# Will this change to a Trainium2 kernel pass its check?

The kernel runs 3 model parts in a row (whispe, codegen350, persimmon) on the 8 cores of one Trainium2 chip. It is written with Tile and Bass and kept as a source tree under src/, which a build step joins into one file. The check builds it, runs it in the instruction-level simulator with the race detector on, and compares the outputs with a reference. The source before the change passes.

## The change

~~~diff
--- a/src/common/softmax.py
+++ b/src/common/softmax.py
@@ -14,7 +14,7 @@
 class Pipeline:
     def __init__(self, env, pool, scores, turns, p, pt):
         self.env, self.pool = env, pool
-        self.scores, self.turns, self.p, self.pt, self.n = scores, turns, p, pt, 0
+        self.scores, self.turns, self.p, self.pt, self.n, self.due = scores, turns, p, pt, 0, []
     def score(self, u):
         nc, c = self.env.nc, self.env.consts
         u.s = self.scores.take([P, u.keys], F32)
@@ -45,7 +45,11 @@
         if self.n % 2:
             nc.scalar.copy(u.pt[:], turned[:])
         else:
-            nc.vector.tensor_copy(u.pt[:], turned[:])
+            self.due.append((u.pt, turned))
+    def copy_due(self):
+        for out, src in self.due:
+            self.env.nc.vector.tensor_copy(out[:], src[:])
+        self.due = []
     def mix(self, u):
         for rt in range(u.tiles):
             self.env.nc.tensor.matmul(u.out()[u.e, :], u.v[:, rt, u.e], u.pt[:, rt, :], start=rt == 0, stop=rt == u.tiles - 1)
@@ -58,6 +62,7 @@
                 self._warm(warm, i)
             if 0 <= i + 1 < n:
                 self.exp(units[i + 1])
+            self.copy_due()
             if 0 <= i < n:
                 self.divide(units[i])
             for u in late:
~~~

## Review

The change defers the even-numbered vector copies of the turned tile into u.pt until copy_due runs in a later turn of the loop. How does the whole of src/common/softmax.py order exp, divide, turn and mix, and where does the late loop stand?

~~~text
$ cat -n src/common/softmax.py | sed -n '1,80p'
1	from src.common.env import ACT, ALU, AXIS, BF16, F32, P
2	CHUNK = 512
3	def place_queries(env, layer, tokens):
4	    out = []
5	    for h in range(2):
6	        out.append(env.arena.place(f"{layer}.q{h}", [P, tokens], BF16))
7	        env.nc.gpsimd.memset(out[h][(1 - h) * P // 2 : (2 - h) * P // 2, :], 0.0)
8	    return out
9	class Unit:
10	    def __init__(self, q, k, v, head, head_dim, qt, keys, causal, out, urgent=False):
11	        self.q, self.k, self.v, self.qt, self.keys, self.causal, self.out, self.urgent = q, k, v, qt, keys, causal, out, urgent
12	        self.e = slice(head * head_dim, (head + 1) * head_dim)
13	        self.tiles = keys // P
14	class Pipeline:
15	    def __init__(self, env, pool, scores, turns, p, pt):
16	        self.env, self.pool = env, pool
17	        self.scores, self.turns, self.p, self.pt, self.n = scores, turns, p, pt, 0
18	    def score(self, u):
19	        nc, c = self.env.nc, self.env.consts
20	        u.s = self.scores.take([P, u.keys], F32)
21	        for a in range(0, u.keys, CHUNK):
22	            z = min(u.keys, a + CHUNK)
23	            last = u.causal and z == u.keys
24	            nc.tensor.matmul(u.s[:, a:z], u.q[:, u.qt * P : (u.qt + 1) * P], u.k[:, a:z], start=True, stop=not last, skip_group_check=u.causal)
25	        if u.causal:
26	            nc.tensor.matmul(u.s[:, u.keys - P :], c.ident[:], c.mask[:], start=False, stop=True, skip_group_check=True)
27	    def exp(self, u):
28	        nc = self.env.nc
29	        low, total, inv = (self.pool.tile([P, 1], F32, name=f"sm_{n}", bufs=3) for n in ("low", "sum", "inv"))
30	        nc.vector.reduce_max(low[:], u.s[:], axis=AXIS.X, negate=True)
31	        u.p = self.p.take([P, u.keys], BF16)
32	        nc.scalar.activation(u.p[:], u.s[:], ACT.Exp, bias=low[:], accum_out=total[:])
33	        u.total, u.inv = total, inv
34	    def divide(self, u):
35	        nc = self.env.nc
36	        nc.vector.reciprocal(u.inv[:], u.total[:])
37	        nc.gpsimd.tensor_scalar(u.p[:], u.p[:], u.inv[:], 1.0, op0=ALU.mult, op1=ALU.mult)
38	    def turn(self, u):
39	        nc = self.env.nc
40	        turned = self.turns.take([P, u.tiles, P], BF16)
41	        for rt in range(u.tiles):
42	            nc.tensor.transpose(turned[:, rt, :], u.p[:, rt * P : (rt + 1) * P], self.env.consts.ident[:])
43	        u.pt = self.pt.take([P, u.tiles, P], BF16)
44	        self.n += 1
45	        if self.n % 2:
46	            nc.scalar.copy(u.pt[:], turned[:])
47	        else:
48	            nc.vector.tensor_copy(u.pt[:], turned[:])
49	    def mix(self, u):
50	        for rt in range(u.tiles):
51	            self.env.nc.tensor.matmul(u.out()[u.e, :], u.v[:, rt, u.e], u.pt[:, rt, :], start=rt == 0, stop=rt == u.tiles - 1)
52	    def run(self, units, after, warm=None):
53	        n, late = len(units), []
54	        for i in range(-2, n + 2):
55	            if i + 2 < n:
56	                self.score(units[i + 2])
57	            if i < 1:
58	                self._warm(warm, i)
59	            if 0 <= i + 1 < n:
60	                self.exp(units[i + 1])
61	            if 0 <= i < n:
62	                self.divide(units[i])
63	            for u in late:
64	                after(u)
65	            late = []
66	            if 0 <= i - 1 < n:
67	                self.turn(units[i - 1])
68	            if 0 <= i - 2:
69	                self.mix(units[i - 2])
70	                late = [units[i - 2]]
71	            if late and (late[0].urgent or i == n + 1):
72	                after(late.pop())
73	            if i > 0:
74	                self._warm(warm, i)
75	            yield i
76	    def _warm(self, warm, i):
77	        self.env.consts.warm(self.env, (warm or {}).get(i, 0), self.turns.next())
~~~

Lines 73 to 77 put _warm on turns.next() between turn and the later copy_due. Hazards: warm or another user of that bank overwrites turned before its copy; u.pt slot reuse; copy behind reduce_max on vector; units left in due at the end. Where are Banks and warm defined?

~~~text
$ grep -rnE 'class Banks|class Ring|def next|def take|def warm|warm\(|warm=|Banks\(|Ring\(|\.run\(' src
src/schedule.py:28:        env.consts.warm(env, 26)
src/schedule.py:47:    warm(env, 2)
src/schedule.py:64:    warm(env, 3)
src/schedule.py:81:    env.consts.warm(env, 8, 5)
src/schedule.py:86:    env.consts.warm(env, 3, 5)
src/schedule.py:111:    drain(project.run(1))
src/schedule.py:114:    keys = project.run(0, False)
src/schedule.py:132:    env.consts.warm(env, 3, 7)
src/schedule.py:134:    env.consts.warm(env, 3, 7)
src/schedule.py:155:    env.consts.warm(env, 3, 7)
src/schedule.py:157:    env.consts.warm(env, 6, 7)
src/common/arena.py:41:class Banks:
src/common/arena.py:44:    def next(self):
src/common/arena.py:46:    def take(self, shape, dtype):
src/common/arena.py:50:class Ring:
src/common/arena.py:53:    def take(self, shape, dtype):
src/common/stream.py:9:    def take(self, n):
src/common/consts.py:19:    def warm(self, env, n, bank=7):
src/common/softmax.py:52:    def run(self, units, after, warm=None):
src/common/softmax.py:58:                self._warm(warm, i)
src/common/softmax.py:74:                self._warm(warm, i)
src/common/softmax.py:76:    def _warm(self, warm, i):
src/common/softmax.py:77:        self.env.consts.warm(self.env, (warm or {}).get(i, 0), self.turns.next())
src/whispe/norm_in.py:9:        self.banks = Banks(env.arena, range(4), "turn")
src/whispe/norm_in.py:25:    def turn(self, third, warm=0):
src/whispe/norm_in.py:29:            env.consts.warm(env, warm)
src/whispe/mlp.py:9:    return hidden(env, Banks(env.arena, banks, "w_up"), st.w_up, lambda kt: env.exchange.inbox.h[b][:, :, kt, :], C.HT, gelu)
src/whispe/mlp.py:15:    Hot(env, f"w_up{b}", (0, 1), (env.nc.scalar,)).run(jobs, [st.w_up, src], [st.hid[b], st.b_up])
src/whispe/mlp.py:18:    yield from Partial(env, Banks(env.arena, banks, "w_dn"), part, C.KT, ("dve", "act")).add(terms, True, True)
src/whispe/attention.py:7:    rings = (Ring(a, [f"w.{n}{i}" for i in range(k)]) for n, k in (("p", 4), ("pt", 3)))
src/whispe/attention.py:8:    pipe = Pipeline(env, pool, Banks(a, (0, 2), "w_s"), Banks(a, (4,), "w_t"), *rings)
src/whispe/attention.py:26:    return pipe.run(units, after, {-1: 3, 0: 5, **{i: 1 for i in range(1, 13)}})
src/whispe/qkv.py:7:        self.banks = Banks(env.arena, (4, 5, 6, 7), "qkv")
src/persimmon/mlp.py:14:    hot.run(jobs, [st.w_up, src], [st.b_up, *pos], Second(env, "p_up", nc.vector, square, [st.hid, *pos]))
src/persimmon/mlp.py:27:    hot.run([job(c) for c in range(2)], [st.hid, st.w_down], [part])
src/persimmon/finish.py:9:def take_residual(env, st):
src/persimmon/finish.py:19:    def take(self, half):
src/codegen350/mlp.py:11:    return hidden(env, Banks(env.arena, (0, 1), "c_up"), st.w_up, lambda kt: env.exchange.inbox.h[b][:, :, kt, :], C.HT, gelu)
src/codegen350/mlp.py:17:    Hot(env, f"c_up{b}", (0, 1), (env.nc.scalar,)).run(jobs, [st.w_up, src], [st.hid, st.bias])
src/codegen350/mlp.py:21:        self.sum = Partial(env, Banks(env.arena, (4, 5, 6, 7), "c_dn"), part, C.KT, ("dve", "act"))
(44 lines in all)
~~~

The grep named src/common/arena.py lines 41 to 53 as defining Banks and Ring. How are banks and rows placed, and do take and next allocate new tiles or reuse one address?

~~~text
$ cat -n src/common/arena.py | sed -n '1,80p'
1	from concourse import mybir
2	BANK, FLOAT32 = 2048, mybir.dt.float32
3	BLOCKS = range(3)
4	def _row(base, *items):
5	    out = {}
6	    for name, size in items:
7	        out[name] = (base, size)
8	        base += size
9	    return out
10	def _end(row):
11	    return max(a + n for a, n in row.values())
12	_W1 = _row(0, ("w.w_k", 2048), ("w.w_q", 2048), ("w.w_v", 2048), ("w.w_o", 16384), ("w.w_up", 8192), ("w.w_down", 8192))
13	_W2 = _row(_end(_W1), ("c.w_kqv", 6144), ("c.w_o", 2048), ("c.w_up", 8192), ("c.w_down", 8192))
14	_W3 = _row(_end(_W2), ("p.w_up", 32768), ("p.w_down", 32768))
15	_HID = _row(0, *[(f"w.hid{b}", 2048) for b in BLOCKS])
16	_P_ACT = _row(_W1["w.w_o"][0], ("p.hid", 4096), ("p.xn_own", 512), ("p.twice", 1024))
17	_IN = _row(_end(_W3), ("in.mix0", 1024), ("in.mix1", 512), *[(f"in.h{b}", 4096) for b in BLOCKS], *[(f"in.parts{b}", 4096) for b in BLOCKS], ("in.cols", 1024))
18	_FRONT = _row(_end(_IN), *[(f"w.x{t}", 2048) for t in range(6)], ("w.q0", 1536), ("w.q1", 1536), ("w.k", 1536), ("w.v", 1536), ("w.h", 12288))
19	_SOFT = _row(_end(_IN), *[(f"w.p{i}", 1536) for i in range(4)], *[(f"w.pt{i}", 1536) for i in BLOCKS])
20	_C_ACT = _row(_end(_IN), ("c.h_own", 1024), ("c.resid", 2048), ("c.q0", 1024), ("c.q1", 1024), ("c.k", 1024), ("c.v", 1024), ("c.mix", 1024), ("c.hid", 4096),
21	              *[(f"c.p{i}", 1024) for i in range(2)], *[(f"c.pt{i}", 1024) for i in range(2)], ("c.y1", 1024))
22	_TABLES = _row(_FRONT["w.h"][0], ("c.wide", 2048))
23	_PART = _row(_FRONT["w.h"][0], ("part0", 4096), ("part1", 4096), ("w.rows", 2048), ("c.rows", 2048))
24	_P_PART = _row(_PART["part0"][0], ("part00", 2048), ("part01", 2048), ("part10", 2048), ("part11", 2048))
25	_BACK = _row(_end(_FRONT), ("w.mix0", 1024), ("w.mix1", 512), ("w.x1", 3072), *[(f"w.h2_own{b}", 512) for b in BLOCKS], ("w.y0", 1536), ("w.own", 2048))
26	_P_BACK = _row(_end(_FRONT), ("p.x_flat", 1024), ("p.y2", 1024), ("p.pos0", 1024), ("p.pos1", 1024))
27	PLAN = {**_W1, **_W2, **_W3, **_HID, **_P_ACT, **_IN, **_FRONT, **_SOFT, **_C_ACT, **_TABLES, **_PART, **_P_PART, **_BACK, **_P_BACK}
28	class Arena:
29	    def __init__(self, env, stack):
30	        self.sbuf = stack.enter_context(env.tc.tile_pool(name="arena", bufs=1))
31	        self.psum = stack.enter_context(env.tc.psum_pool(name="banks", bufs=1))
32	    def place(self, name, shape, dtype):
33	        at, size = PLAN[name]
34	        n = {"bfloat16": 2, "float32": 4}[dtype.name]
35	        for d in shape[1:]:
36	            n *= d
37	        assert n <= size, (name, n, size)
38	        return self.sbuf.tile(list(shape), dtype, name=name.replace(".", "_"), offset=at)
39	    def bank(self, first, shape, dtype, name):
40	        return self.psum.tile(list(shape), dtype, name=name, tag=f"bank{first}_{name}", offset=first * BANK)
41	class Banks:
42	    def __init__(self, arena, firsts, name):
43	        self.arena, self.firsts, self.name, self.n = arena, firsts, name, 0
44	    def next(self):
45	        return self.firsts[self.n % len(self.firsts)]
46	    def take(self, shape, dtype):
47	        first = self.next()
48	        self.n += 1
49	        return self.arena.bank(first, shape, dtype, self.name)
50	class Ring:
51	    def __init__(self, arena, names):
52	        self.arena, self.names, self.n = arena, names, 0
53	    def take(self, shape, dtype):
54	        self.n += 1
55	        return self.arena.place(self.names[(self.n - 1) % len(self.names)], shape, dtype)
~~~

The grep named src/whispe/attention.py line 8 with turns on bank 4. Which units, rings, warm counts and neighbours does that pipeline have?

~~~text
$ cat -n src/whispe/attention.py | sed -n '1,70p'
1	from src.common.arena import Banks, Ring
2	from src.common.env import ALU, F32, P
3	from src.common.softmax import Pipeline, Unit
4	from src.whispe import config as C
5	def attention(env, st, pool, order):
6	    a, nc, box = env.arena, env.nc, env.exchange.inbox
7	    rings = (Ring(a, [f"w.{n}{i}" for i in range(k)]) for n, k in (("p", 4), ("pt", 3)))
8	    pipe = Pipeline(env, pool, Banks(a, (0, 2), "w_s"), Banks(a, (4,), "w_t"), *rings)
9	    units, banks, left = [], {}, [4, 2]
10	    for qt in order:
11	        for h in range(C.HEADS_HERE):
12	            units.append(Unit(st.q[h], st.k, st.v, h, C.HEAD_DIM, qt, C.TOKENS, False, lambda qt=qt: mixed(qt), h and qt in (order[3], order[-1])))
13	    def mixed(qt):
14	        if qt not in banks:
15	            banks[qt] = a.bank(6, [P, P], F32, "w_m")
16	        return banks[qt]
17	    def after(u):
18	        if u.e.start == 0:
19	            return
20	        g, b, first = u.qt // 4, u.qt // 2 % 2, u.qt % 2 * 4
21	        out, src = st.mix[g][:, first : first + 4, b * C.BLOCK : (b + 1) * C.BLOCK], mixed(u.qt)[:].rearrange("p (s i) -> p s i", s=4)
22	        nc.vector.tensor_scalar(out, src, st.cols.col("b_v"), None, op0=ALU.add)
23	        left[g] -= 1
24	        if not left[g]:
25	            env.exchange.scatter(box.mix[g][:], st.mix[g][:].rearrange("p s i -> p (s i)"))
26	    return pipe.run(units, after, {-1: 3, 0: 5, **{i: 1 for i in range(1, 13)}})
~~~

The arena lines place turns as a tile per take at one bank, and whispe line 26 gives warm counts of 1 for i from 1 to 12. What memory does Consts.warm write at the bank it receives, and through which tile or raw address?

~~~text
$ cat -n src/common/consts.py | sed -n '1,60p'
1	from concourse.masks import make_causal_mask, make_identity
2	from src.common.env import ALU, BF16, F32, P
3	MASKED = -1e30
4	class Consts:
5	    def __init__(self, env, pool):
6	        nc, self.pool = env.nc, pool
7	        self.ident = pool.tile([P, P], BF16, name="ident")
8	        make_identity(nc, self.ident[:])
9	        self.mask = pool.tile([P, P], BF16, name="causal")
10	        make_causal_mask(nc, self.mask[:], mask_val=MASKED)
11	        self.ones = pool.tile([P, P], BF16, name="ones")
12	        nc.vector.memset(self.ones[:], 1.0)
13	        self.zeros = pool.tile([P, 512], BF16, name="zeros")
14	        nc.vector.memset(self.zeros[:], 0.0)
15	        self.spare, self.one = (pool.tile([P, 1], F32, name=n) for n in ("spare", "one"))
16	        nc.vector.memset(self.one[:], 1.0)
17	        self.minus_half = pool.tile([P, 4], F32, name="minus_half")
18	        nc.vector.memset(self.minus_half[:], -0.5)
19	    def warm(self, env, n, bank=7):
20	        ps = env.arena.bank(bank, [P, 512], F32, "warm") if n else None
21	        for _ in range(n):
22	            env.nc.tensor.matmul(ps[:], self.zeros[:, :P], self.zeros[:], start=True, stop=True)
23	    def table(self, env, func):
24	        env.nc.scalar.activation(self.spare[:], self.minus_half[:, :1], func, scale=0.0, bias=self.one[:])
25	    def probe(self, env, ap, bank=7):
26	        ps = env.arena.bank(bank, [P, ap.shape[1]], F32, "probe")
27	        return env.nc.tensor.matmul(ps[:], self.ident[:], ap, start=True, stop=True)
28	def make_pair_swap(env, pool, ident, heads, head_dim, rotated):
29	    nc = env.nc
30	    swap = pool.tile([P, P], BF16, name="pair_swap")
31	    nc.vector.memset(swap[:], 0.0)
32	    for h in range(heads):
33	        span = slice(h * head_dim, h * head_dim + rotated)
34	        src = ident[:, span].rearrange("p (j two) -> p j two", two=2)
35	        dst = swap[:, span].rearrange("p (j two) -> p j two", two=2)
36	        nc.vector.tensor_copy(dst[:, :, 1], src[:, :, 0])
37	        nc.vector.tensor_scalar(dst[:, :, 0], src[:, :, 1], -1.0, None, op0=ALU.mult)
38	    return swap
~~~

The earlier grep showed schedule.py lines 81 to 157 with warm on banks 5 and 7. How does the schedule drive the attention generator, and who runs between its yields?

~~~text
$ cat -n src/schedule.py | sed -n '1,80p'
1	from src.codegen350 import attention as c_attention
2	from src.codegen350 import mlp as c_mlp
3	from src.codegen350 import norm_in as c_norm
4	from src.codegen350 import qkv as c_qkv
5	from src.codegen350 import setup as c_setup
6	from src.common.env import ACT, BF16, P, RANKS
7	from src.common.exchange import Exchange
8	from src.common.order import chain, drain, play, weave
9	from src.common.stream import Stream
10	from src.common.vectors import BiasRows
11	from src.persimmon import finish as p_finish
12	from src.persimmon import mlp as p_mlp
13	from src.persimmon import norm_in as p_norm
14	from src.persimmon import setup as p_setup
15	from src.whispe import attention as w_attention
16	from src.whispe import merge as w_merge
17	from src.whispe import mlp as w_mlp
18	from src.whispe import norm_in as w_norm
19	from src.whispe import qkv as w_qkv
20	from src.whispe import setup as w_setup
21	def run(env, stack, const, pool):
22	    env.stream, env.bias = Stream(env), BiasRows(env, const, 1024)
23	    w, c, p = w_setup.load(env, const), c_setup.load_small(env, const), p_setup.load_small(env, const)
24	    c_setup.load(env, c)
25	    env.exchange = Exchange(env, stack, 28)
26	    w_setup.place(env, w)
27	    with env.tc.manual_schedule():
28	        env.consts.warm(env, 26)
29	        att = whispe_front(env, const, pool, w)
30	        w_setup.place_hidden(env, w)
31	        whispe_attention(env, const, pool, w, c, p, att)
32	        whispe_mlp(env, const, pool, w, c, p)
33	        down = codegen(env, const, pool, w, c, p)
34	        persimmon(env, w, c, p, down)
35	def part(env, n):
36	    return env.arena.place(f"part{n % 2}", [P, RANKS, 256], BF16)
37	def whispe_front(env, const, pool, w):
38	    norm, project, warm = w_norm.NormIn(env, w, pool), w_qkv.Project(env, w), env.consts.warm
39	    w_setup.turn_gains(env, w, const)
40	    norm.moments(0)
41	    norm.normalize(0)
42	    norm.moments(1)
43	    norm.normalize(1)
44	    for tt in (2, 3, 4):
45	        norm.moments(tt)
46	    norm.turn(0, 2)
47	    warm(env, 2)
48	    norm.affine(0)
49	    w_setup.turn(env, w, const)
50	    norm.normalize(2)
51	    norm.normalize(3)
52	    norm.moments(5)
53	    project.turned("k", 0)
54	    project.turned("q", 0)
55	    project.values(0)
56	    norm.turn(1, 2)
57	    norm.affine(1)
58	    norm.normalize(4)
59	    norm.normalize(5)
60	    project.turned("k", 1)
61	    project.turned("q", 1)
62	    project.values(1)
63	    norm.turn(2, 2)
64	    warm(env, 3)
65	    norm.affine(2)
66	    project.turned("k", 2)
67	    att = w_attention.attention(env, w, pool, (2, 3, 0, 1, 4, 5))
68	    play(att)
69	    project.values(2)
70	    project.turned("q", 2)
71	    return att
72	def whispe_attention(env, const, pool, w, c, p, att):
73	    fold = w_setup.fold(env, w, const)
74	    play((att, 3))
75	    for _ in range(5):
76	        play(att, fold)
77	    play((att, 4))
78	    c_setup.widen(env, c)
79	    merge = w_merge.merge(env, w, pool, 0)
80	    play(merge, (att, 2), (fold, 3))
~~~

The second half of schedule.py is unread. Which work is interleaved with the attention turns there?

~~~text
$ cat -n src/schedule.py | sed -n '81,160p'
81	    env.consts.warm(env, 8, 5)
82	    drain(fold, merge, att)
83	    c_setup.turn(env, c, const)
84	    p_setup.turn(env, p, const)
85	    env.consts.table(env, ACT.Gelu_apprx_tanh)
86	    env.consts.warm(env, 3, 5)
87	def whispe_mlp(env, const, pool, w, c, p):
88	    p_setup.load(env, p, "w_up", env.consts.probe(env, env.exchange.inbox.h[1][:, 0, 0, :]))
89	    w_mlp.up_hot(env, w, 1)
90	    fold = c_setup.fold(env, c, const)
91	    for _ in w_mlp.up(env, w, 0):
92	        play((fold, 3))
93	    merge = w_merge.merge(env, w, pool, 1)
94	    play(merge)
95	    for b in (1, 0):
96	        for _ in w_mlp.down(env, w, b, part(env, 1 - b)):
97	            play((fold, 2), merge)
98	    drain(merge, fold)
99	    c_setup.place(env, c)
100	    up, p_fold = w_mlp.up(env, w, 2), p_setup.fold(env, p, const)
101	    play((p_fold, 2), (up, 4))
102	    w_mlp.finish(env, w, 1, 6)
103	    norm = {b: c_norm.norm_in(env, c, pool, w.y0, b, (4, 7)[b]) for b in (1, 0)}
104	    play((p_fold, 1), norm[1], (p_fold, 2), norm[1], p_fold)
105	    drain(norm[1])
106	    w_mlp.finish(env, w, 0, 5)
107	    play(norm[0], p_fold, norm[0], p_fold)
108	    drain(norm[0], p_fold, w_mlp.down(env, w, 2, part(env, 0)))
109	def codegen(env, const, pool, w, c, p):
110	    project = c_qkv.Project(env, c, pool)
111	    drain(project.run(1))
112	    c_mlp.up_hot(env, c, 1)
113	    env.consts.table(env, ACT.Exp)
114	    keys = project.run(0, False)
115	    play(keys)
116	    p_setup.load(env, p, "w_down", project.last)
117	    drain(keys, p_setup.scale(env, p))
118	    down = [c_mlp.Down(env, c, b, part(env, b)) for b in (0, 1)]
119	    weave(c_attention.attention(env, c, pool, (1,)), down[1].mlp())
120	    drain(down[1].attention())
121	    add = p_setup.add(env, p)
122	    queries, att = project.queries(0), c_attention.attention(env, c, pool, (0,))
123	    play(queries, add)
124	    drain(queries)
125	    play((att, 3), add, att, add)
126	    drain(att)
127	    c_mlp.finish(env, c, 1, 2)
128	    p_setup.place(env, p)
129	    y1 = c.y1[:, :, 32:64]
130	    norm = p_norm.norm_in(env, p, pool, y1, 3)
131	    play(norm)
132	    env.consts.warm(env, 3, 7)
133	    play(norm)
134	    env.consts.warm(env, 3, 7)
135	    drain(norm)
136	    p_finish.send_residual(env, p, y1)
137	    drain(c_mlp.up(env, c, 0), add)
138	    w_mlp.finish(env, w, 2, 2)
139	    w_mlp.rows_out(env, w, 1)
140	    return down[0]
141	def persimmon(env, w, c, p, down):
142	    p_mlp.up(env, p)
143	    drain(down.mlp(), down.attention())
144	    p_finish.take_residual(env, p)
145	    for half in range(2):
146	        p_mlp.down(env, p, 0, half)
147	    c_mlp.finish(env, c, 0, 6)
148	    c_mlp.rows_out(env, c, 7)
149	    finish = [p_finish.Finish(env, p, tt, 2 + tt) for tt in range(2)]
150	    p_mlp.down(env, p, 1, 0)
151	    for half in range(2):
152	        finish[0].take(half)
153	    p_mlp.down(env, p, 1, 1)
154	    finish[0].send()
155	    env.consts.warm(env, 3, 7)
156	    finish[1].take(0)
157	    env.consts.warm(env, 6, 7)
158	    finish[1].take(1)
159	    finish[1].send()
~~~

A turned tile and the warm tile share one bank, so the rule for reusing an offset decides. What do the docs pages say of offsets, release and overlapping tiles?

~~~text
$ grep -rnE 'offset=|overlap|released|release' docs
(library or docs, not printed)
~~~

consts.py lines 19 to 22 write [P, 512] float32 at the given bank through a new tile, so in whispe it lies on bank 4 over turned. docs 02-tile.md lines 29 to 61 were pointed to: what happens to a read of a tile after another tile on its bytes has been written?

~~~text
$ cat -n docs/trainium-docs/programming-models/02-tile.md | sed -n '26,100p'
(library or docs, not printed)
~~~

02-tile.md lines 48 to 66 say a first write waits for the last use of older tiles on its bytes; schedule.py plays other stages between the att turns. Hazards: (A) warm over turned against the later copy, (B) a cycle by DVE work queued between. Where do the docs say how manual_schedule orders instructions?

~~~text
$ grep -rnE 'manual_schedule|Deadlock' docs
(library or docs, not printed)
~~~

schedule.py line 80 plays merge before two att turns and line 82 drains it. For hazard B, which PE and vector instructions does src/whispe/merge.py hold?

~~~text
$ cat -n src/whispe/merge.py | sed -n '1,50p'
1	from src.common.env import ACT, ALU, BF16, F32, P
2	from src.common.norms import norm_columns
3	from src.whispe import config as C
4	def merge(env, st, pool, g):
5	    nc, box = env.nc, env.exchange.inbox
6	    first, last = C.GROUPS[g]
7	    own = slice(first, last)
8	    y = env.arena.bank(7, [P, C.KT, last - first], F32, "w_y")
9	    for ct in range(C.KT):
10	        nc.tensor.matmul(y[:, ct, :], st.own[:, ct * P : (ct + 1) * P], env.consts.ident[: C.OWN, own], start=ct == 0, stop=False, skip_group_check=True)
11	    for ct in range(C.KT):
12	        env.bias.onto_features("w.b_o", y[:, ct, :], ct, False)
13	    yield
14	    for ct in range(C.KT):
15	        for r in range(C.KT):
16	            nc.tensor.matmul(y[:, ct, :], st.w_o[:, r, ct * P : (ct + 1) * P], box.mix[g][:, r, :], start=False, stop=r == C.KT - 1, skip_group_check=True)
17	    near = pool.tile([P, C.KT, last - first], BF16, name="x1_near", bufs=1)
18	    nc.vector.tensor_copy(near[:], y[:])
19	    nc.scalar.copy(st.x1[:, :, own], y[:])
20	    sums = env.arena.bank(5, [P, 2, last - first], F32, "w_ln")
21	    blocks = {f - first: f // C.BLOCK for f in range(first, last, C.BLOCK)}
22	    outs = {f: st.h2_own[b][:] for f, b in reversed(blocks.items())}
23	    def sent(f):
24	        b = blocks[f]
25	        env.exchange.gather(box.h[b][:].rearrange("p r k i -> p r (k i)"), st.h2_own[b][:].rearrange("p k i -> p (k i)"))
26	    bias = st.cols.col("b_down").unsqueeze(2).broadcast_to([P, C.KT, last - first])
27	    yield from norm_columns(env, pool, sums, outs, st.x1[:, :, own], near[:], C.EPS, sent, ACT.Gelu_apprx_tanh if g else ACT.Exp)
28	    nc.gpsimd.tensor_tensor(st.x1[:, :, own], st.x1[:, :, own], bias, op=ALU.add)
~~~

merge.py lines 14 to 18 put matmuls and then a vector copy after its first yield, which line 82 of schedule.py drains before att. The grep pointed to 02-tile.md lines 184 to 206: does Tile keep the written order while holding a slot until the last use written later?

~~~text
$ cat -n docs/trainium-docs/programming-models/02-tile.md | sed -n '182,212p'
(library or docs, not printed)
~~~

Docs: written order is kept per engine while slots wait for last use. schedule.py line 27 has manual_schedule() without engines. The merge route closes the cycle alone. Does the check stop with a cycle of waits?

## Verdict

1. Even-numbered vector copies of turned into u.pt move from turn to copy_due in the next iteration.
2. Before, the copy was written before _warm(i) (softmax.py lines 48, 74). consts.py lines 20 to 22 write bank 4 through a new tile over whispe's turned (arena.py line 40, attention.py line 8). The documented rule makes that first write wait for turned's last use, now the later copy.
3. schedule.py line 27 fixes the written order of each engine. The att plays in lines 68 to 80 are 1 + 3 + 5 + 4 + 2 = 15, so i runs from -2 to 12. At i = 12 unit 11 is turned, self.n is 12, its copy is due, and warm is 1 (attention.py line 26).
4. Line 82 drains merge before att. merge.py line 16 puts matmuls on PE after that warm; line 18 puts a vector copy that reads them ahead of the due copy. Warm waits for the due copy, which stands behind line 18, which waits for matmuls behind warm: a cycle.
5. Closed: reduce_max ahead of copy_due reads scores written before warm; mix follows copy_due; the range ends at n + 1, so nothing stays due. The next turned tile is taken after copy_due.
6. Still open: whether Tile reports a stale read first, weighed less than the cycle in 4.

Forecast: deadlock.

## The check

~~~text
tile_stack_whispe_codegen350_persimmon.py: 33 modules, 1282 lines
E   concourse.bass_interp.DeadlockException: Deadlock detected!
E   Tile warm_997 (needed by I-998, InstMatmult from src/common/consts.py:22) is waiting for a slot of tag 'bank4_warm' of pool 'banks' (bufs=1); live tiles on the bytes of that tag's free slots: w_t_982.
E   If tiles on the same bytes must be live at the same time, give one of them other bytes, for example with offset= or a larger ring window.
Core 0 deadlocked waiting for tile slot warm_997 (space=PSUM, bytes=262144, tag=Some("bank4_warm_banks_105")) in I-998
(cores stuck: [0]; every core's waits and its program are in check.log)
1 failed
~~~

## Finding the cause

The output names warm_997 waiting at consts.py line 22 for a bank that w_t_982 holds. Which instruction does the release of w_t_982 wait for, and what stands ahead of it on the vector engine?

~~~text
$ grep -rnE 'w_t_982|warm_997|softmax.py|blocked|DVE' check.log
382:Core 0, ins I-1119, InstTensorCopy from src/common/softmax.py:51 deadlocked waiting for instruction I-1115, InstTensorTensor from src/common/norms.py:38 to start in instruction I-1119
383:Core 0, ins I-1120, InstMatmult from src/common/softmax.py:55 deadlocked waiting for instruction I-1119, InstTensorCopy from src/common/softmax.py:51 to complete in instruction I-1120
384:Core 0, ins I-1120, InstMatmult from src/common/softmax.py:55 deadlocked waiting for instruction I-1104, InstMatmult from src/common/norms.py:30 to start in instruction I-1120
385:Core 0, ins I-1121, InstMatmult from src/common/softmax.py:55 deadlocked waiting for instruction I-1119, InstTensorCopy from src/common/softmax.py:51 to complete in instruction I-1121
386:Core 0, ins I-1121, InstMatmult from src/common/softmax.py:55 deadlocked waiting for instruction I-1120, InstMatmult from src/common/softmax.py:55 to start in instruction I-1121
387:Core 0, ins I-1122, InstMatmult from src/common/softmax.py:55 deadlocked waiting for instruction I-1119, InstTensorCopy from src/common/softmax.py:51 to complete in instruction I-1122
388:Core 0, ins I-1122, InstMatmult from src/common/softmax.py:55 deadlocked waiting for instruction I-1121, InstMatmult from src/common/softmax.py:55 to start in instruction I-1122
389:Core 0, ins I-1123, InstMatmult from src/common/softmax.py:55 deadlocked waiting for instruction I-1119, InstTensorCopy from src/common/softmax.py:51 to complete in instruction I-1123
390:Core 0, ins I-1123, InstMatmult from src/common/softmax.py:55 deadlocked waiting for instruction I-1122, InstMatmult from src/common/softmax.py:55 to start in instruction I-1123
391:Core 0, ins I-1124, InstMatmult from src/common/softmax.py:55 deadlocked waiting for instruction I-1119, InstTensorCopy from src/common/softmax.py:51 to complete in instruction I-1124
392:Core 0, ins I-1124, InstMatmult from src/common/softmax.py:55 deadlocked waiting for instruction I-1123, InstMatmult from src/common/softmax.py:55 to start in instruction I-1124
393:Core 0, ins I-1125, InstMatmult from src/common/softmax.py:55 deadlocked waiting for instruction I-1119, InstTensorCopy from src/common/softmax.py:51 to complete in instruction I-1125
394:Core 0, ins I-1125, InstMatmult from src/common/softmax.py:55 deadlocked waiting for instruction I-1124, InstMatmult from src/common/softmax.py:55 to start in instruction I-1125
395:Core 0, ins I-1126, InstTensorScalarPtr from src/whispe/attention.py:22 deadlocked waiting for instruction I-1125, InstMatmult from src/common/softmax.py:55 to complete in instruction I-1126
396:Core 0, ins I-1126, InstTensorScalarPtr from src/whispe/attention.py:22 deadlocked waiting for instruction I-1119, InstTensorCopy from src/common/softmax.py:51 to start in instruction I-1126
401:Core 0, ins I-1130, InstMatmult from src/common/vectors.py:23 deadlocked waiting for instruction I-1125, InstMatmult from src/common/softmax.py:55 to start in instruction I-1130
[cut]
~~~

The output shows the bank as the shared resource. Which lines of src/codegen350/setup.py, whose widen runs between att turns 10 and 11, touch PE banks?

~~~text
$ grep -rnE 'def |bank\(|nc\.|yield' src/codegen350/setup.py
9:def load_small(env, const):
20:def load(env, st):
29:def widen(env, st):
34:        nc.gpsimd.memset(wide, rest)
38:                nc.gpsimd.tensor_copy(pair[:, :, :, two], rows[:])
39:def turn(env, st, const):
41:    st.cols = turn_rows(env, const, env.arena.bank(3, [P, 128], BF16, "cols"), st.rows, st.spans, "c")
44:        turned = env.arena.bank(3, [P, C.TT, P], BF16, "table")
46:            nc.tensor.transpose(turned[:, t, :], st.wide[:, n, t, :], env.consts.ident[:])
47:        nc.scalar.copy(table[:], turned[:].rearrange("p t q -> p (t q)"))
49:def fold(env, st, const):
50:    ps = env.arena.bank(3, [P, 3 + C.HT], F32, "fold")
51:    yield from fold_bias(env, ps[:, :3], st.w_kqv, st.cols.exact("b_a"))
52:    yield from fold_bias(env, ps[:, 3:], st.w_up, st.cols.exact("b_a"))
54:    env.nc.vector.tensor_copy(st.bias[:, :3], ps[:, :3])
55:    env.nc.vector.tensor_scalar(st.bias[:, 1:2], ps[:, 1:2], C.SCALE, None, op0=ALU.mult)
56:    env.nc.vector.tensor_tensor(st.bias[:, 3:], ps[:, 3:], st.cols.col("b_up"), op=ALU.add)
57:    yield
58:    yield from fold_gain(env, st.w_kqv, st.cols.col("g_a"), "pool")
59:    yield from fold_gain(env, st.w_up, st.cols.col("g_a"), "pool")
60:def place(env, st):
~~~

check.log line 382 shows the copy I-1119 held behind I-1115 of norms.py line 38, and the setup.py lines show widen on gpsimd without a bank. Which instruction stands in the log between I-998 and the merge's vector copy?

~~~text
$ grep -rnE 'ins I-(998|999|10[0-9][0-9]),.*(merge.py|consts.py)|ins I-11(03|04|15), ' check.log
2:Core 0, ins I-1003, InstMatmult from src/common/consts.py:22 deadlocked waiting for instruction I-998, InstMatmult from src/common/consts.py:22 to start in instruction I-1003
3:Core 0, ins I-1004, InstMatmult from src/common/consts.py:22 deadlocked waiting for instruction I-1003, InstMatmult from src/common/consts.py:22 to start in instruction I-1004
4:Core 0, ins I-1005, InstMatmult from src/common/consts.py:22 deadlocked waiting for instruction I-1004, InstMatmult from src/common/consts.py:22 to start in instruction I-1005
5:Core 0, ins I-1006, InstMatmult from src/common/consts.py:22 deadlocked waiting for instruction I-1005, InstMatmult from src/common/consts.py:22 to start in instruction I-1006
6:Core 0, ins I-1007, InstMatmult from src/common/consts.py:22 deadlocked waiting for instruction I-1006, InstMatmult from src/common/consts.py:22 to start in instruction I-1007
7:Core 0, ins I-1008, InstMatmult from src/common/consts.py:22 deadlocked waiting for instruction I-1007, InstMatmult from src/common/consts.py:22 to start in instruction I-1008
8:Core 0, ins I-1009, InstMatmult from src/common/consts.py:22 deadlocked waiting for instruction I-1008, InstMatmult from src/common/consts.py:22 to start in instruction I-1009
9:Core 0, ins I-1010, InstMatmult from src/common/consts.py:22 deadlocked waiting for instruction I-1009, InstMatmult from src/common/consts.py:22 to start in instruction I-1010
10:Core 0, ins I-1016, InstMatmult from src/whispe/merge.py:16 deadlocked waiting for instruction I-1010, InstMatmult from src/common/consts.py:22 to start in instruction I-1016
11:Core 0, ins I-1017, InstMatmult from src/whispe/merge.py:16 deadlocked waiting for instruction I-1016, InstMatmult from src/whispe/merge.py:16 to start in instruction I-1017
12:Core 0, ins I-1018, InstMatmult from src/whispe/merge.py:16 deadlocked waiting for instruction I-1017, InstMatmult from src/whispe/merge.py:16 to start in instruction I-1018
13:Core 0, ins I-1019, InstMatmult from src/whispe/merge.py:16 deadlocked waiting for instruction I-1018, InstMatmult from src/whispe/merge.py:16 to start in instruction I-1019
14:Core 0, ins I-1020, InstMatmult from src/whispe/merge.py:16 deadlocked waiting for instruction I-1019, InstMatmult from src/whispe/merge.py:16 to start in instruction I-1020
15:Core 0, ins I-1021, InstMatmult from src/whispe/merge.py:16 deadlocked waiting for instruction I-1020, InstMatmult from src/whispe/merge.py:16 to start in instruction I-1021
16:Core 0, ins I-1022, InstMatmult from src/whispe/merge.py:16 deadlocked waiting for instruction I-1021, InstMatmult from src/whispe/merge.py:16 to start in instruction I-1022
17:Core 0, ins I-1023, InstMatmult from src/whispe/merge.py:16 deadlocked waiting for instruction I-1022, InstMatmult from src/whispe/merge.py:16 to start in instruction I-1023
[cut]
~~~

Bank 5 is a candidate for warm in whispe, since merge.py line 20 takes it only after its first yield. Do norm_columns in src/common/norms.py take any bank or tile of their own?

~~~text
$ grep -rnE 'bank|tile\(|matmul|yield|def ' src/common/norms.py
3:def row_moments(env, pool, mv, x):
7:    stats = pool.tile([rows, n, nc.vector.BN_STATS_DIM], F32, name="ln_stats")
11:def affine_columns(env, out, turned, gain, bias, engine):
16:def norm_columns(env, pool, sums, outs, x, x_bf16, eps, sent, then=ACT.Gelu_apprx_tanh):
23:        nc.tensor.matmul(sums[:, 0, :], env.consts.ones[:], x_bf16[:, t, :], start=t == 0, stop=t == tiles - 1)
24:    yield
25:    c = pool.tile(wide, F32, name="lc_c", bufs=1)
27:    sq = pool.tile(wide, BF16, name="lc_sq", bufs=1)
30:        nc.tensor.matmul(sums[:, 1, :], env.consts.ones[:], sq[:, t, :], start=t == 0, stop=t == tiles - 1)
31:    yield
32:    std, scale = (pool.tile([P, n], F32, name=f"lc_{k}", bufs=1) for k in ("std", "scale"))
33:    nc.scalar.activation(std[:], sums[:, 1, :], ACT.Sqrt, bias=eps_tile(env, pool, eps), scale=1.0 / dim)
40:def eps_tile(env, pool, eps):
44:        tile = env.consts.pool.tile([P, 1], F32, name="eps")
~~~

The norms.py lines take no bank there; the slot wait in the message is warm's, on the turned bank. The bank above it is 5 in whispe and 3 in codegen350, where the tile of mix lies from its first mix. Do src/persimmon/setup.py lines resumed around codegen350 attention leave a bank 3 tile in use?

~~~text
$ grep -rnE 'def |bank\(|yield|fold' src/persimmon/setup.py
2:from src.common.fold import add_high, fold_bias, scale_high
7:def load_small(env, const):
15:def load(env, st, name, behind=None):
19:def turn(env, st, const):
20:    st.cols = turn_rows(env, const, env.arena.bank(3, [P, 128], BF16, "cols"), st.rows, st.spans, "p")
21:def fold(env, st, const):
22:    ps = env.arena.bank(3, [P, C.HT], F32, "fold")
23:    yield from fold_bias(env, ps, st.w_up, st.cols.exact("b_m"))
26:def scale(env, st):
28:def add(env, st):
30:def place(env, st):
~~~

Codegen350's queries are played and drained at schedule.py lines 123 and 124, before its second attention is first played at line 125. Which banks do the takes in src/codegen350/qkv.py use?

~~~text
$ grep -rnE 'def |bank|take|yield' src/codegen350/qkv.py
5:    def __init__(self, env, st, pool):
7:        self.banks = Banks(env.arena, (0, 1), "c_qkv")
8:    def flat(self, n, b):
10:        ps = self.banks.take([P, C.SPAN], F32)
16:    def rotate(self, name, flat, b):
19:        swapped = self.env.arena.bank(2, [P, C.SPAN], F32, "c_rot")
30:    def turn_values(self, flat, b):
32:        turned = self.env.arena.bank(3, [P, 2, P], BF16, "c_v")
36:    def run(self, b, queries=True):
38:        yield
41:        yield
44:            yield
48:    def queries(self, b):
50:        yield
~~~

The projection takes banks 0 and 1 (c_qkv, line 7), 2 (line 19) and 3 (line 32), and its queries are drained at schedule.py line 124 before the second attention; p fold on bank 3 is drained at line 108. Does warm on the bank above turned, 5 in whispe and 3 in codegen350, let the kernel pass with the deferred copies kept?

The message names warm_997 in I-998 (consts.py line 22), waiting for the bytes of w_t_982. Both lie on bank 4, because _warm passes turns.next() and whispe gives turns the bank (4,). At i = 12 turn takes w_t_982 and appends its copy to due; _warm then writes the bank, while the copy stands in the iteration i = 13. schedule.py line 82 drains merge in between. In check.log, PE holds I-1003 to I-1010 and then merge.py line 16 (I-1016 on) behind I-998, while the due copy I-1119 is held behind I-1115 of norms.py line 38 on its engine, which is part of merge and needs those matmuls. The line self.due.append, which replaced the immediate copy, set this off.

~~~diff
--- a/src/common/softmax.py
+++ b/src/common/softmax.py
@@ -79,5 +79,5 @@
                 self._warm(warm, i)
             yield i
     def _warm(self, warm, i):
-        self.env.consts.warm(self.env, (warm or {}).get(i, 0), self.turns.next())
+        self.env.consts.warm(self.env, (warm or {}).get(i, 0), self.turns.next() + 1)
 
~~~

The build likely orders the kernel, since warm no longer writes a bank with a copy due: bank 5 in whispe, and bank 3 in codegen350 before its first mix. The 8 cores then likely run without a race, and the outputs likely match the reference.

~~~text
tile_stack_whispe_codegen350_persimmon.py: 33 modules, 1282 lines
Relative error of output 0 in the simulator: 3.471e-03
Relative error of output 1 in the simulator: 5.095e-03
Relative error of output 2 in the simulator: 5.961e-03
1 passed
~~~

## Why

The change moved the vector copy that reads turned (src/common/softmax.py) into the next iteration, while _warm still wrote the same PSUM bank, 4 in whispe. At i = 12 matmul I-998 of warm_997 waited for the bytes of w_t_982. The matmuls of merge.py line 16 stood behind I-998, and the due copy I-1119 stood behind I-1115 (src/common/norms.py line 38), a later step of the same merge, which needs them. Tile's scheduler reported this deadlock at the build. Moving warm to turns.next() + 1, with the copies still deferred, passed; that one edit also moved codegen350's warm.

In these runs, whispe's warm at i = 12 on the turned bank passed with the vector copy written before it and failed with that copy written after it and after merge, while warm on the next bank passed with the deferred copy.

Read before the verdict: src/common/softmax.py:1-80, src/common/arena.py:1-80, src/whispe/attention.py:1-70, src/common/consts.py:1-60, src/schedule.py:1-80, src/schedule.py:81-160, docs/trainium-docs/programming-models/02-tile.md:26-100, src/whispe/merge.py:1-50, docs/trainium-docs/programming-models/02-tile.md:182-212.
